# Will this change to a Trainium2 kernel pass its check?

The kernel runs 3 model parts in a row (siglip, confl, internlm) on the 8 cores of one Trainium2 chip. It is written with Tile and Bass and kept as a source tree under src/, which a build step joins into one file. The check builds it, runs it in the instruction-level simulator with the race detector on, and compares the outputs with a reference. The source before the change passes.

## The change

~~~diff
--- a/src/common/own.py
+++ b/src/common/own.py
@@ -5,10 +5,18 @@
 ALU = mybir.AluOpType
 BANK = 5
 BIAS = (0, 1, 4, 5, 6, 7)
+DIRECT = (0, 3, 4)
+def place(a, h, k, W):
+    return a.f32(BANK + h, W) if k in DIRECT else a["xown"][:, h, 0:W]
+def stat(a, h):
+    return a.bank[BANK + h][:, 500:502]
 def total(nc, a, s, h, k, W):
     t, ps, recv, sel = nc.tensor, a.f32(BANK + h, W), a[f"recv{h}"], a["sel"]
     t.wait_ge(s.own_dve[h], 2 * k)
-    t.matmul(ps, a["selg"][:, :], a["brow"][:, BIAS[k], 0:W], start=True, stop=False, skip_group_check=True)
+    t.wait_ge(s.own_act[h], sum(j < k for j in DIRECT))
+    if k in DIRECT:
+        t.matmul(ps, a["ident32"][:, :], a["xown"][:, h, 0:W], start=True, stop=False, skip_group_check=True)
+    t.matmul(ps, a["selg"][:, :], a["brow"][:, BIAS[k], 0:W], start=k not in DIRECT, stop=False, skip_group_check=True)
     for u in range(2):
         t.wait_ge(s.sct[h][u], ARRIVE * (k + 1))
         for g in range(4):
@@ -18,21 +26,22 @@
     v, x = nc.vector, a["xown"][:, h, 0:W]
     v.drain()
     v.wait_ge(s.own_pe[h], 2 * k + 1)
-    v.scalar_tensor_tensor(x, a.f32(BANK + h, W), factor, x, ALU.mult, ALU.add)
-    v.drain()
-    rows(nc, a, s, h, W)
-def rows(nc, a, s, h, W):
+    if k not in DIRECT:
+        v.scalar_tensor_tensor(x, a.f32(BANK + h, W), factor, x, ALU.mult, ALU.add)
+        v.drain()
+    rows(nc, a, s, h, place(a, h, k, W))
+def rows(nc, a, s, h, x):
     v, st, mv = nc.vector, a["st"][:, h, :], a["mv"][:, h, :]
-    v.bn_stats(st, a["xown"][:, h, 0:W])
+    v.bn_stats(st, x)
     v.drain()
     v.bn_aggr(mv, st)
     v.drain()
     v.scalar_tensor_tensor(mv[:, 1:2], mv[:, 0:1], mv[:, 0:1], mv[:, 1:2], ALU.mult, ALU.add).then_inc(s.own_dve[h], 1)
 def average(nc, a, s, h, k):
     nc.tensor.wait_ge(s.own_dve[h], 2 * k + 1)
-    nc.tensor.matmul(a.f32(BANK + h, 2), a["gsum"][:, :], a["mv"][:, h, :], start=True, stop=True).then_inc(s.own_pe[h], 1)
+    nc.tensor.matmul(stat(a, h), a["gsum"][:, :], a["mv"][:, h, :], start=True, stop=True, skip_group_check=True).then_inc(s.own_pe[h], 1)
 def moments(nc, a, s, h, k, eps):
-    v, ps, tot = nc.vector, a.f32(BANK + h, 2), a["tot"][:, h, :]
+    v, ps, tot = nc.vector, stat(a, h), a["tot"][:, h, :]
     v.wait_ge(s.own_pe[h], 2 * k + 2)
     v.tensor_scalar(tot[:, 1:2], ps[:, 1:2], eps, None, ALU.add)
     v.drain()
@@ -41,11 +50,14 @@
 def normalize(nc, a, s, h, k, W, eps, gain, bias):
     v, xn, tmp, K = nc.vector, a[f"xn{h}"][:, 0:W], a[f"tmp{h}"][:, 0:W], W // 32
     mean, r = moments(nc, a, s, h, k, eps)
-    v.scalar_tensor_tensor(tmp, a["xown"][:, h, 0:W], mean, gain, ALU.subtract, ALU.mult)
+    v.scalar_tensor_tensor(tmp, place(a, h, k, W), mean, gain, ALU.subtract, ALU.mult)
     v.drain()
     v.scalar_tensor_tensor(xn, tmp, r, bias, ALU.mult, ALU.add)
     v.drain()
     v.transpose(a[f"hsend{h}"][:, 0:W].rearrange("p (c t) -> p c t", c=K), xn.rearrange("p (q c) -> p c q", c=K)).then_inc(s.own_dve[h], 1)
+def save(nc, a, s, h, k, W):
+    nc.scalar.wait_ge(s.own_dve[h], 2 * k + 2)
+    nc.scalar.copy(a["xown"][:, h, 0:W], place(a, h, k, W)).then_inc(s.own_act[h], 1)
 def launch(nc, a, s, h, k, W, hold=True):
     nc.gpsimd.wait_ge(s.own_dve[h], 2 * k + 2)
     exchange.gather(nc, s, a[f"hall{h}"][:, :, 0:W], a[f"hsend{h}"][:, 0:W], s.gat[h])
--- a/src/common/sems.py
+++ b/src/common/sems.py
@@ -5,7 +5,7 @@
 rot_act tab_pe tab_dve tab_act glu_pe glu_act glu_dve cv_pe cv_dve cv_tr
 cv_act sent kt_pe kt_act il_pe il_dve il_act il_sq fold_dve il_fold
 fold_pe fold_w fold_k hand_pe y_dve""".split()
-HALVES = ["own_pe", "own_dve"]
+HALVES = ["own_pe", "own_dve", "own_act"]
 REMOTE = ["gat0", "gat1", "sct00", "sct01", "sct10", "sct11", "conv", "yout0", "yout1", "yout2", "last", "free"]
 class Sems:
     def __init__(self, tc):
--- a/src/confl/chain.py
+++ b/src/confl/chain.py
@@ -17,7 +17,7 @@
     v.wait_ge(s.hand_pe, h + 1)
     v.tensor_copy(x[:, 0:W], ps[:, 0:W])
     v.drain()
-    own.rows(nc, a, s, h, W)
+    own.rows(nc, a, s, h, x[:, 0:W])
 def norm(a, n):
     return (a["normL"][:, 2 * n, :], a["normL"][:, 2 * n + 1, :]) if n < 4 else (a["normO"][:, 0, :], a["normO"][:, 1, :])
 def settle(nc, a, s, h, k, n):
--- a/src/schedule.py
+++ b/src/schedule.py
@@ -24,6 +24,7 @@
     take = lambda h: chain.handover(nc, a, s, h, 1, 288)
     go = lambda h, k, n: chain.settle(nc, a, s, h, k, n)
     out = lambda h, k: own.launch(nc, a, s, h, k, 256)
+    keep = lambda h, k: own.save(nc, a, s, h, k, 256)
     def finish():
         vectors.keep(nc, a.f32(7, vs.w), a["vecS"][:, 0 : vs.w], (s.vec_pe, 2), s.vec_dve)
         for eng in (nc.scalar, nc.vector, nc.tensor):
@@ -38,6 +39,8 @@
     schain.collect(nc, a, s, 1)
     schain.settle(nc, a, s, 1)
     own.launch(nc, a, s, 1, 0, 288)
+    for h in range(2):
+        own.save(nc, a, s, h, 0, 288)
     for eng in (nc.scalar, nc.vector, nc.tensor):
         eng.wait_ge(s.vec_dve, 3)
         eng.wait_ge(s.tab_act, 7)
@@ -71,10 +74,12 @@
     go(0, 3, 2)
     out(0, 3)
     key(1)
+    keep(0, 3)
     got(1, 3, 1.0)
     go(1, 3, 2)
     out(1, 3)
     key(2)
+    keep(1, 3)
     nc.tensor.wait_ge(s.dn_act, 33)
     nc.tensor.wait_ge(s.dn_dve, 7)
     conv.glu(nc, a, s, stream, 0, 4, C1)
@@ -95,6 +100,7 @@
         go(h, 4, 3)
         out(h, 4)
         key(6 - h)
+        keep(h, 4)
     up2 = lambda j, h, hooks: ff.up(nc, a, s, stream, h, "f2", 18 + 4 * j, 5, C("b_f2up"), cplan.F2UP, hooks)
     down2 = lambda j, h, hooks, later=None: ff.down(nc, a, s, stream, h, "f2", 18 + 4 * j, (48 + 4 * j, 37 + 4 * j, 11), cplan.F2DOWN, hooks, later)
     for t in range(2):
~~~

## Review

The change moves the owner sums of rounds 0, 3 and 4 into PSUM, adds own_act, and copies back on the scalar engine. What does src/common/own.py hold before the change, including launch, total and the bank constants?

~~~text
$ cat -n src/common/own.py | sed -n '1,70p'
1	from concourse import mybir
2	from src.common import exchange
3	from src.common.exchange import ARRIVE
4	from src.common.rsqrt import rsqrt
5	ALU = mybir.AluOpType
6	BANK = 5
7	BIAS = (0, 1, 4, 5, 6, 7)
8	def total(nc, a, s, h, k, W):
9	    t, ps, recv, sel = nc.tensor, a.f32(BANK + h, W), a[f"recv{h}"], a["sel"]
10	    t.wait_ge(s.own_dve[h], 2 * k)
11	    t.matmul(ps, a["selg"][:, :], a["brow"][:, BIAS[k], 0:W], start=True, stop=False, skip_group_check=True)
12	    for u in range(2):
13	        t.wait_ge(s.sct[h][u], ARRIVE * (k + 1))
14	        for g in range(4):
15	            i = t.matmul(ps[32 * g : 32 * g + 32, :], sel[:, u, :], recv[:, u, g * W : g * W + W], start=False, stop=u == 1, skip_group_check=True)
16	    i.then_inc(s.own_pe[h], 1)
17	def update(nc, a, s, h, k, W, factor=1.0):
18	    v, x = nc.vector, a["xown"][:, h, 0:W]
19	    v.drain()
20	    v.wait_ge(s.own_pe[h], 2 * k + 1)
21	    v.scalar_tensor_tensor(x, a.f32(BANK + h, W), factor, x, ALU.mult, ALU.add)
22	    v.drain()
23	    rows(nc, a, s, h, W)
24	def rows(nc, a, s, h, W):
25	    v, st, mv = nc.vector, a["st"][:, h, :], a["mv"][:, h, :]
26	    v.bn_stats(st, a["xown"][:, h, 0:W])
27	    v.drain()
28	    v.bn_aggr(mv, st)
29	    v.drain()
30	    v.scalar_tensor_tensor(mv[:, 1:2], mv[:, 0:1], mv[:, 0:1], mv[:, 1:2], ALU.mult, ALU.add).then_inc(s.own_dve[h], 1)
31	def average(nc, a, s, h, k):
32	    nc.tensor.wait_ge(s.own_dve[h], 2 * k + 1)
33	    nc.tensor.matmul(a.f32(BANK + h, 2), a["gsum"][:, :], a["mv"][:, h, :], start=True, stop=True).then_inc(s.own_pe[h], 1)
34	def moments(nc, a, s, h, k, eps):
35	    v, ps, tot = nc.vector, a.f32(BANK + h, 2), a["tot"][:, h, :]
36	    v.wait_ge(s.own_pe[h], 2 * k + 2)
37	    v.tensor_scalar(tot[:, 1:2], ps[:, 1:2], eps, None, ALU.add)
38	    v.drain()
39	    v.scalar_tensor_tensor(tot[:, 2:3], ps[:, 0:1], ps[:, 0:1], tot[:, 1:2], ALU.mult, ALU.subtract)
40	    return ps[:, 0:1], rsqrt(v, tot[:, 2:3], a["nw"][:, h, :, 0:1])
41	def normalize(nc, a, s, h, k, W, eps, gain, bias):
42	    v, xn, tmp, K = nc.vector, a[f"xn{h}"][:, 0:W], a[f"tmp{h}"][:, 0:W], W // 32
43	    mean, r = moments(nc, a, s, h, k, eps)
44	    v.scalar_tensor_tensor(tmp, a["xown"][:, h, 0:W], mean, gain, ALU.subtract, ALU.mult)
45	    v.drain()
46	    v.scalar_tensor_tensor(xn, tmp, r, bias, ALU.mult, ALU.add)
47	    v.drain()
48	    v.transpose(a[f"hsend{h}"][:, 0:W].rearrange("p (c t) -> p c t", c=K), xn.rearrange("p (q c) -> p c q", c=K)).then_inc(s.own_dve[h], 1)
49	def launch(nc, a, s, h, k, W, hold=True):
50	    nc.gpsimd.wait_ge(s.own_dve[h], 2 * k + 2)
51	    exchange.gather(nc, s, a[f"hall{h}"][:, :, 0:W], a[f"hsend{h}"][:, 0:W], s.gat[h])
52	    if hold:
53	        nc.gpsimd.wait_ge(s.gat[h], ARRIVE * (k + 1))
~~~

src/common/own.py lines 8 to 48 showed that total ends at own_pe 2k+1, that update adds factor times PSUM to xown, and that average overwrites columns 0 to 1 of the same bank. What order does src/schedule.py give these calls, and with which factors?

~~~text
$ cat -n src/schedule.py | sed -n '1,80p'
1	from concourse import mybir
2	from src import prologue
3	from src.common import outputs, own, plan, vectors
4	from src.common.arena import Arena
5	from src.common.sems import Sems
6	from src.common.stream import Stream
7	from src.common.warm import table, warm
8	from src.confl import attn, chain, conv, ff, tables
9	from src.confl import plan as cplan
10	from src.confl import qkv as cqkv
11	from src.internlm import keys, mix, scores, spread
12	from src.internlm import qkv as iqkv
13	from src.siglip import attn as sattn
14	from src.siglip import chain as schain
15	from src.siglip import ff as sff
16	from src.siglip import start
17	ACT = mybir.ActivationFunctionType
18	BF = mybir.dt.bfloat16
19	def blocks(nc, a, s, stream, vs, vc, vt, full):
20	    S, C = (lambda n: a["vecS"][:, vs.col[n] :]), (lambda n: a["vecC"][:, vc.col[n] :])
21	    C1 = lambda n: C(n)[:, 0:1]
22	    key = lambda c: keys.chunk(nc, a, s, stream, c, (4, 7))
23	    got = lambda h, k, factor: chain.collect(nc, a, s, h, k, factor)
24	    take = lambda h: chain.handover(nc, a, s, h, 1, 288)
25	    go = lambda h, k, n: chain.settle(nc, a, s, h, k, n)
26	    out = lambda h, k: own.launch(nc, a, s, h, k, 256)
27	    def finish():
28	        vectors.keep(nc, a.f32(7, vs.w), a["vecS"][:, 0 : vs.w], (s.vec_pe, 2), s.vec_dve)
29	        for eng in (nc.scalar, nc.vector, nc.tensor):
30	            eng.wait_ge(s.vec_dve, 1)
31	    start.run(nc, a, s, stream, S("b_q"), finish)
32	    sattn.run(nc, a, s, stream)
33	    table(nc, a, ACT.Gelu_apprx_tanh, 0)
34	    schain.settle(nc, a, s, 0)
35	    own.launch(nc, a, s, 0, 0, 288)
36	    prologue.columns(nc, a, s, vt, vc)
37	    tables.norms(nc, a, s, stream)
38	    schain.collect(nc, a, s, 1)
39	    schain.settle(nc, a, s, 1)
40	    own.launch(nc, a, s, 1, 0, 288)
41	    for eng in (nc.scalar, nc.vector, nc.tensor):
42	        eng.wait_ge(s.vec_dve, 3)
43	        eng.wait_ge(s.tab_act, 7)
44	    up_bias = a["vecS"][:, vs.col["b_up"] : vs.col["b_up"] + 4], S("b_up_t")
45	    sff.up(nc, a, s, stream, 0, up_bias, {})
46	    tables.expand(nc, a, s, stream, a["taps"])
47	    cqkv.clear(nc, a, s)
48	    sff.down(nc, a, s, stream, 0, {})
49	    sff.up(nc, a, s, stream, 1, up_bias, {3: lambda: take(0), 4: lambda: go(0, 1, 0)})
50	    sff.down(nc, a, s, stream, 1, {1: lambda: out(0, 1)})
51	    table(nc, a, ACT.Silu, 1)
52	    tables.turn(nc, a, s)
53	    up1 = lambda h, hooks: ff.up(nc, a, s, stream, h, "f1", 10 + 4 * h, 2, C("b_f1up"), cplan.F1UP, hooks)
54	    down1 = lambda h, hooks: ff.down(nc, a, s, stream, h, "f1", 10 + 4 * h, (24 + 4 * h, 20 + 4 * h, 4), cplan.F1DOWN, hooks)
55	    up1(0, {2: lambda: take(1), 3: lambda: go(1, 1, 0)})
56	    down1(0, {0: lambda: out(1, 1)})
57	    nc.tensor.wait_ge(s.tab_dve, 3)
58	    key(0)
59	    up1(1, {1: lambda: got(0, 2, 0.5), 2: lambda: go(0, 2, 1), 3: lambda: own.launch(nc, a, s, 0, 2, 256, False)})
60	    down1(1, {})
61	    cqkv.project(nc, a, s, stream, 0, 3, (28, 4), C1, {1: lambda: got(1, 2, 0.5), 2: lambda: go(1, 2, 1)})
62	    out(1, 2)
63	    cqkv.rotate(nc, a, s, 0)
64	    cqkv.project(nc, a, s, stream, 1, 3, (28, 4), C1)
65	    table(nc, a, ACT.Exp, 2)
66	    cqkv.rotate(nc, a, s, 1)
67	    for h in range(2):
68	        outputs.send(nc, s, full[0], a[f"y0_{h}"][:, :], h, s.yout0)
69	    attn.run(nc, a, s, stream, 8, 4, (32, 28, 4), 3)
70	    table(nc, a, ACT.Sigmoid, 3)
71	    go(0, 3, 2)
72	    out(0, 3)
73	    key(1)
74	    got(1, 3, 1.0)
75	    go(1, 3, 2)
76	    out(1, 3)
77	    key(2)
78	    nc.tensor.wait_ge(s.dn_act, 33)
79	    nc.tensor.wait_ge(s.dn_dve, 7)
80	    conv.glu(nc, a, s, stream, 0, 4, C1)
~~~

src/schedule.py lines 34 to 77 showed the settle and launch order, with key(1) between out(0, 3) and the new keep(0, 3). What follows from line 80, including round 4 and round 5 and the readers after keep(h, 4)?

~~~text
$ cat -n src/schedule.py | sed -n '80,150p'
80	    conv.glu(nc, a, s, stream, 0, 4, C1)
81	    conv.glu(nc, a, s, stream, 1, 4, C1)
82	    table(nc, a, ACT.Silu, 4)
83	    nc.tensor.wait_ge(s.kt_act, 6)
84	    conv.taps(nc, a, s)
85	    iqkv.angles(nc, a)
86	    for c in (3, 4):
87	        keys.chunk(nc, a, s, stream, c, (2, 3))
88	    conv.norm(nc, a, s, C1)
89	    nc.tensor.wait_ge(s.kt_act, 10)
90	    for j, h in enumerate((1, 0)):
91	        conv.project(nc, a, s, stream, h, (40 + 4 * j, 33 + 2 * j, 7 + 2 * j), {})
92	    nc.tensor.wait_ge(s.cv_dve, 4)
93	    for h in (1, 0):
94	        got(h, 4, 1.0)
95	        go(h, 4, 3)
96	        out(h, 4)
97	        key(6 - h)
98	    up2 = lambda j, h, hooks: ff.up(nc, a, s, stream, h, "f2", 18 + 4 * j, 5, C("b_f2up"), cplan.F2UP, hooks)
99	    down2 = lambda j, h, hooks, later=None: ff.down(nc, a, s, stream, h, "f2", 18 + 4 * j, (48 + 4 * j, 37 + 4 * j, 11), cplan.F2DOWN, hooks, later)
100	    for t in range(2):
101	        iqkv.fold(nc, a, s, stream, C(f"ilm_g{t}"), t)
102	    up2(0, 1, {})
103	    down2(0, 1, {})
104	    up2(1, 0, {3: lambda: got(1, 5, 0.5)})
105	    def last_norm():
106	        own.average(nc, a, s, 1, 5)
107	        chain.final(nc, a, s, 1, 5)
108	        spread.square(nc, a, s)
109	    def last_spread():
110	        spread.average(nc, a, s, 11)
111	        spread.normalize(nc, a, s)
112	    rest = []
113	    down2(1, 0, {0: last_norm, 2: last_spread}, rest)
114	    spread.launch(nc, a, s)
115	    nc.gpsimd.wait_ge(s.gat[1], 96)
116	    for send in rest:
117	        send()
118	    key(7)
119	    warm(nc, a, 16, 0)
120	def tail(nc, a, s, full):
121	    outputs.send(nc, s, full[2], a["y1_1"][:, :], 0, s.yout1)
122	    table(nc, a, ACT.Exp, 5)
123	    iqkv.project(nc, a, s, 6)
124	    iqkv.rotate(nc, a, s)
125	    scores.cached(nc, a, s, lambda: own.total(nc, a, s, 0, 5, 256))
126	    scores.softmax(nc, a, s, lambda: own.update(nc, a, s, 0, 5, 256, 0.5))
127	    nc.sync.wait_ge(s.yout0, 16 * 8)
128	    nc.sync.wait_ge(s.il_pe, 8)
129	    nc.sync.nop().then_inc(s.fin, 1)
130	    nc.scalar.wait_ge(s.yout1, 16 * 4)
131	    nc.scalar.nop().then_inc(s.fin1, 1)
132	    own.average(nc, a, s, 0, 5)
133	    chain.final(nc, a, s, 0, 5)
134	    nc.gpsimd.wait_ge(s.y_dve, 4)
135	    outputs.send(nc, s, full[1], a["y1_0"][:, :], 0, s.yout2)
136	def run(tc, ins, outs):
137	    nc = tc.nc
138	    ins = {n: t[(slice(None),) * len(t.shape)] for n, t in ins.items()}
139	    a = Arena(nc, plan.SLAB)
140	    for table in plan.tables():
141	        a.place(table)
142	    s, stream = Sems(tc), Stream(tc)
143	    vs, vc, vt = vectors.Vectors(), vectors.Vectors(), vectors.Vectors()
144	    rows = (outs[0], outs[1][0:256, :], outs[1][256:512, :])
145	    full = [nc.dram_tensor(f"full{i}", list(o.shape), BF) for i, o in enumerate(rows)]
146	    done = {(s.fin, 1): [full[0][:, :]], (s.fin1, 1): [full[2][:, :]], (s.fin3, 1): [full[1][:, :]], (s.fin2, 1): a.listed(None, range(8))}
147	    with tc.tile_critical(name="layers", done=done):
148	        prologue.first(nc, a, s, stream, ins, vs, vc, vt)
149	        prologue.later(nc, a, s, stream, ins)
150	        blocks(nc, a, s, stream, vs, vc, vt, full)
~~~

The tile xown and the bank list matter because the change moves data between them. Which lines of src/ name xown, and which of them write it?

~~~text
$ grep -rnE 'xown|ident32' src
src/internlm/scores.py:27:        x = t.transpose(a.f32(3, 256)[:, g * 128 : g * 128 + 128], a["sT"][:, g * 128 : g * 128 + 128], a["ident32"][:, :])
src/common/warm.py:6:    nc.scalar.activation(a["junk"][0:1, i : i + 1], a["ident32"][0:1, 0:1], func)
src/common/consts.py:14:    v.tensor_copy(a["ident32"][:, :], ident[:, :])
src/common/plan.py:16:                ("perm", BF, 128, 128), ("fold", F, 128, 32), ("ident32", F, 128, 128), ("junk", F, 128, 8), ("ones", F, 128, 1))
src/common/plan.py:21:    yield chain(11072, 22528, ("xown", F, 128, 2, 288), *both("xn", BF, 288), *both("tmp", F, 288), ("normO", BF, 128, 2, 256),
src/common/own.py:18:    v, x = nc.vector, a["xown"][:, h, 0:W]
src/common/own.py:26:    v.bn_stats(st, a["xown"][:, h, 0:W])
src/common/own.py:44:    v.scalar_tensor_tensor(tmp, a["xown"][:, h, 0:W], mean, gain, ALU.subtract, ALU.mult)
src/confl/chain.py:8:    v, t, x, y, ps = nc.vector, nc.tensor, a["xown"][:, h, :], a[f"y0_{h}"], a.f32(own.BANK + h, Ws)
src/confl/chain.py:27:    v, x, tmp, (gain, bias) = nc.vector, a["xown"][:, h, 0:W], a[f"tmp{h}"][:, 0:W], norm(a, 4)
src/siglip/entry.py:60:        nc.scalar.copy(a["xown"][:, h, 0:W], ps).then_inc(s.res_act, 1)
~~~

The xown grep showed that src/siglip/entry.py line 60 writes xown on the scalar engine with res_act. Hazards now open are that residual write, later users of banks 5 and 6, start semantics at columns 500 to 501, float32 matmul precision, and waiting order. Which lines wait for res_act?

~~~text
$ grep -rnE 'res_act|own\.|own_act|own_dve|own_pe' src
src/schedule.py:26:    out = lambda h, k: own.launch(nc, a, s, h, k, 256)
src/schedule.py:35:    own.launch(nc, a, s, 0, 0, 288)
src/schedule.py:40:    own.launch(nc, a, s, 1, 0, 288)
src/schedule.py:59:    up1(1, {1: lambda: got(0, 2, 0.5), 2: lambda: go(0, 2, 1), 3: lambda: own.launch(nc, a, s, 0, 2, 256, False)})
src/schedule.py:106:        own.average(nc, a, s, 1, 5)
src/schedule.py:125:    scores.cached(nc, a, s, lambda: own.total(nc, a, s, 0, 5, 256))
src/schedule.py:126:    scores.softmax(nc, a, s, lambda: own.update(nc, a, s, 0, 5, 256, 0.5))
src/schedule.py:132:    own.average(nc, a, s, 0, 5)
src/internlm/spread.py:16:    nc.tensor.wait_ge(s.own_dve[1], own_done)
src/common/own.py:10:    t.wait_ge(s.own_dve[h], 2 * k)
src/common/own.py:16:    i.then_inc(s.own_pe[h], 1)
src/common/own.py:20:    v.wait_ge(s.own_pe[h], 2 * k + 1)
src/common/own.py:30:    v.scalar_tensor_tensor(mv[:, 1:2], mv[:, 0:1], mv[:, 0:1], mv[:, 1:2], ALU.mult, ALU.add).then_inc(s.own_dve[h], 1)
src/common/own.py:32:    nc.tensor.wait_ge(s.own_dve[h], 2 * k + 1)
src/common/own.py:33:    nc.tensor.matmul(a.f32(BANK + h, 2), a["gsum"][:, :], a["mv"][:, h, :], start=True, stop=True).then_inc(s.own_pe[h], 1)
src/common/own.py:36:    v.wait_ge(s.own_pe[h], 2 * k + 2)
src/common/own.py:48:    v.transpose(a[f"hsend{h}"][:, 0:W].rearrange("p (c t) -> p c t", c=K), xn.rearrange("p (q c) -> p c q", c=K)).then_inc(s.own_dve[h], 1)
src/common/own.py:50:    nc.gpsimd.wait_ge(s.own_dve[h], 2 * k + 2)
src/common/sems.py:4:v_act v_dve res_pe res_act vec_in cst_dve vec_pe vec_dve rot_pe rot_dve
src/common/sems.py:8:HALVES = ["own_pe", "own_dve"]
src/confl/chain.py:5:    own.total(nc, a, s, h, k, W)
src/confl/chain.py:6:    own.update(nc, a, s, h, k, W, factor)
src/confl/chain.py:8:    v, t, x, y, ps = nc.vector, nc.tensor, a["xown"][:, h, :], a[f"y0_{h}"], a.f32(own.BANK + h, Ws)
src/confl/chain.py:9:    own.total(nc, a, s, h, k, Ws)
src/confl/chain.py:11:    v.wait_ge(s.own_pe[h], 2 * k + 1)
src/confl/chain.py:12:    v.tensor_tensor(y[:, :], ps, x[:, 0:Ws], own.ALU.add).then_inc(s.y_dve, 1)
src/confl/chain.py:20:    own.rows(nc, a, s, h, W)
src/confl/chain.py:24:    own.average(nc, a, s, h, k)
src/confl/chain.py:25:    own.normalize(nc, a, s, h, k, W, EPS, *norm(a, n))
src/confl/chain.py:28:    mean, r = own.moments(nc, a, s, h, k, EPS)
src/confl/chain.py:29:    v.scalar_tensor_tensor(tmp, x, mean, gain, own.ALU.subtract, own.ALU.mult)
src/confl/chain.py:31:    v.scalar_tensor_tensor(a[f"y1_{h}"][:, :], tmp, r, bias, own.ALU.mult, own.ALU.add).then_inc(s.y_dve, 1)
src/siglip/chain.py:4:    own.total(nc, a, s, h, 0, W)
src/siglip/chain.py:5:    own.update(nc, a, s, h, 0, W)
src/siglip/chain.py:7:    own.average(nc, a, s, h, 0)
src/siglip/chain.py:8:    own.normalize(nc, a, s, h, 0, W, EPS, a["normS"][:, 0, :], a["normS"][:, 1, :])
src/siglip/qkv.py:73:            t.wait_ge(s.res_act, 2)
src/siglip/entry.py:60:        nc.scalar.copy(a["xown"][:, h, 0:W], ps).then_inc(s.res_act, 1)
~~~

The grep showed the res_act wait at src/siglip/qkv.py line 73 on an object t, and src/siglip/entry.py line 60 as the writer. Is line 73 reached unconditionally, and is t the tensor engine?

~~~text
$ cat -n src/siglip/qkv.py | sed -n '30,90p'
30	    nc.scalar.wait_ge(s.col_act, 1)
31	    nc.scalar.wait_ge(*stream.at(plan.WK))
32	    for c in range(K):
33	        x = nc.scalar.activation(a["sg_qkv"][:, 1, c, :], a["sw_qkv"][:, 1, c, :], ACT.Copy, scale=a["gainA"][:, c : c + 1])
34	    x.then_inc(s.fold_k, 1)
35	def biases(nc, a, s, cols, v):
36	    part = slice(4, 6) if v else slice(0, 4)
37	    nc.vector.wait_ge(s.fold_pe, 1 + v)
38	    nc.vector.tensor_tensor(a["qkvb"][0:DH, part], a.f32(FOLD[2 * v], 6)[0:DH, part], cols[0:DH, part], ALU.add).then_inc(s.fold_dve, 1)
39	def keys(nc, a, s, h):
40	    t, h1, w = nc.tensor, a["h1"], a["sg_qkv"]
41	    t.wait_ge(s.n1_act, 2 * h + 2)
42	    t.wait_ge(s.n1_evd, 2 * h + 2)
43	    for g in range(4):
44	        i, hd = g // 2, g % 2
45	        t.wait_ge(*((s.fold_w, 1), (s.fold_k, 1))[i])
46	        if g == 3 and h == 0:
47	            t.wait_ge(s.fold_dve, 1)
48	        ps = a.f32(BANKS[g])[0:DH, h * 256 : h * 256 + 256]
49	        for c in range(K):
50	            x = t.matmul(ps, w[:, i, c, hd * DH : hd * DH + DH], h1[:, c, h * 256 : h * 256 + 256], start=c == 0, stop=c == K - 1, skip_group_check=True)
51	        x.then_inc(s.qk_pe, 1)
52	def keep(nc, a, s):
53	    nc.vector.wait_ge(s.fold_dve, 1)
54	    for eng in (nc.vector, nc.scalar, nc.tensor):
55	        eng.wait_ge(s.zero, 1)
56	    for g in range(4):
57	        i, hd = g // 2, g % 2
58	        ps, b = a.f32(BANKS[g])[0:DH, :], a["qkvb"][0:DH, g : g + 1]
59	        if i:
60	            nc.scalar.wait_ge(s.fold_dve, 1)
61	            nc.scalar.wait_ge(s.qk_pe, 5 + g)
62	            nc.scalar.activation(a["kT"][0:DH, hd, :], ps, ACT.Identity, bias=b).then_inc(s.qk_act, 1)
63	        else:
64	            nc.vector.wait_ge(s.qk_pe, 5 + g)
65	            nc.vector.tensor_scalar(a["qT"][0:DH, hd, :], ps, b, SCALE, ALU.add, ALU.mult).then_inc(s.qk_dve, 1)
66	def values(nc, a, s):
67	    t, h1, w = nc.tensor, a["h1"], a["sg_qkv"]
68	    t.wait_ge(s.fold_w, 2)
69	    t.wait_ge(s.fold_dve, 2)
70	    for u in range(4):
71	        ps = a.f32((u + 2) % 4, QKV)
72	        if u == 2:
73	            t.wait_ge(s.res_act, 2)
74	        for c in range(K):
75	            x = t.matmul(ps, h1[:, c, u * 128 : u * 128 + 128], w[:, 2, c, :], start=c == 0, stop=c == K - 1)
76	        x.then_inc(s.v_pe, 1)
77	        eng, sem = ((nc.scalar, s.v_act), (nc.vector, s.v_dve))[u % 2]
78	        eng.wait_ge(s.v_pe, u + 1)
79	        (eng.tensor_copy if u % 2 else eng.copy)(a["V"][:, u, 0:QKV], ps).then_inc(sem, 1)
~~~

src/siglip/qkv.py lines 67 to 73 showed that the tensor engine waits for res_act 2 inside values, in the loop at u equal to 2. Whether banks 5 and 6 are free while they hold the live sums depends on every PSUM user. Which lines of src/ take a PSUM view through a.f32 or a.bank, and with which bank numbers?

~~~text
$ grep -rnE 'a\.f32\(|a\.bf\(|a\.bank|\.bank\[|BANKS? ?=|self\.bank|psum' src
src/prologue.py:21:    ps, loaded = a.f32(7, vs.w), (s.vec_in, 16 * len(vs.loads))
src/prologue.py:58:        ps = a.f32(i, vec.w)
src/schedule.py:28:        vectors.keep(nc, a.f32(7, vs.w), a["vecS"][:, 0 : vs.w], (s.vec_pe, 2), s.vec_dve)
src/internlm/mix.py:6:    t, ps = nc.tensor, a.f32(7, 256)
src/internlm/mix.py:26:            x = t.matmul(a.f32(bank), a["mixI"][:, g * 128 : g * 128 + 128], a["iw_o"][:, g, cols], start=g == 0, stop=g == 1)
src/internlm/mix.py:30:        (eng.tensor_copy if n % 2 else eng.copy)(part[:, cols], a.f32(bank)).then_inc(sem, 1)
src/internlm/mix.py:39:    t, ps, recv = nc.tensor, a.f32(6, 256), flat(a["recv1"])
src/internlm/spread.py:7:BANK = 6
src/internlm/spread.py:17:    nc.tensor.matmul(a.f32(BANK, 1), a["gsum"][:, :], a["mv"][:, 1, 0:1], start=True, stop=True).then_inc(s.il_pe, 1)
src/internlm/spread.py:21:    v.tensor_scalar(tot[:, 1:2], a.f32(BANK, 1), -1.0 / 256, -EPS, ALU.mult, ALU.add)
src/internlm/scores.py:8:    t, ps = nc.tensor, a.f32(2, 256)
src/internlm/scores.py:27:        x = t.transpose(a.f32(3, 256)[:, g * 128 : g * 128 + 128], a["sT"][:, g * 128 : g * 128 + 128], a["ident32"][:, :])
src/internlm/scores.py:31:    return a.bank[1][:, 256:258]
src/internlm/scores.py:33:    v, sc = a.f32(3, 256).rearrange("p (g s) -> p g s", g=2), nc.scalar
src/internlm/qkv.py:29:            x = t.matmul(a.bank[bank][:, lo : lo + B], w, tokens.tile(a["hall1"], c, 1), start=c == 0, stop=c == K - 1)
src/internlm/qkv.py:32:    nc.scalar.copy(a["vT"][:, :], a.f32(7, B)).then_inc(s.il_act, 1)
src/internlm/qkv.py:46:    turn(nc, a, by_group(a.f32(0, 2 * B)), by_group(a["it1"][:, :]), q).then_inc(s.il_dve, 1)
src/internlm/qkv.py:48:    turn(nc, a, a.f32(1, B), a["it2"][:, 0:B], a["rot"][:, :])
src/common/warm.py:4:        nc.tensor.matmul(a.f32(bank), a["ident"][:, :], zeros, start=True, stop=True, skip_group_check=True)
src/common/arena.py:5:BANKS = 8
src/common/arena.py:12:        self.bank = [nc.alloc_psum_tensor(f"bank{i}", [128, 512], F32) for i in range(BANKS)]
src/common/arena.py:21:        return [self.t[n][(slice(None),) * len(self.t[n].shape)] for n in names] + [self.bank[b][:, :] for b in banks]
src/common/arena.py:25:        return self.bank[i][:, 0:n]
src/common/arena.py:27:        return self.bank[i][:, :].bitcast(BF16)[:, 0:n]
src/common/mlp.py:10:        ps = a.f32((n + m) % 2, 256)
src/common/mlp.py:31:        ps, on_dve = a.f32(2 + q % 2, cols), q in dve
src/common/vectors.py:34:        ps, k = a.f32(banks[j // per]), min(per, n - j)
src/common/own.py:6:BANK = 5
src/common/own.py:9:    t, ps, recv, sel = nc.tensor, a.f32(BANK + h, W), a[f"recv{h}"], a["sel"]
src/common/own.py:21:    v.scalar_tensor_tensor(x, a.f32(BANK + h, W), factor, x, ALU.mult, ALU.add)
src/common/own.py:33:    nc.tensor.matmul(a.f32(BANK + h, 2), a["gsum"][:, :], a["mv"][:, h, :], start=True, stop=True).then_inc(s.own_pe[h], 1)
src/common/own.py:35:    v, ps, tot = nc.vector, a.f32(BANK + h, 2), a["tot"][:, h, :]
src/common/attention.py:11:    nc.tensor.matmul(a.f32(i % 2), q(i % 2, i // 2), k(i % 2), start=True, stop=True).then_inc(s.at_s, 1)
src/common/attention.py:14:    nc.vector.tensor_reduce(a["sm"][:, i % 4, 0:1], a.f32(i % 2), AX.X, ALU.max, negate=True).then_inc(s.at_m, 1)
src/common/attention.py:20:    nc.scalar.activation(a["P"][:, i % 3, :], a.f32(i % 2), ACT.Exp, bias=sm[:, 0:1], accum_out=sm[:, 1:2]).then_inc(s.at_e, 1)
src/common/attention.py:30:    t, P, ps = nc.tensor, a["P"][:, i % 3, :], a.f32(5 + i % 2)
src/common/attention.py:41:    nc.scalar.copy(a["PT"][:, i % 2, :], a.f32(5 + i % 2)).then_inc(s.at_c, 1)
src/common/attention.py:44:    return a.bank[PV[i // 4][i % 2]][lo : lo + dh, 0:256]
src/confl/chain.py:8:    v, t, x, y, ps = nc.vector, nc.tensor, a["xown"][:, h, :], a[f"y0_{h}"], a.f32(own.BANK + h, Ws)
src/confl/conv.py:18:            x = t.matmul(a.f32(GLU[h][i], 256), w[:, i, c, :], tokens.half(hall, c), start=c == 0, stop=c == K - 1)
(57 lines in all)
~~~

The PSUM grep showed src/common/attention.py lines 30 and 41 using banks 5 + i % 2, the same banks as own.BANK + h. src/schedule.py calls sattn.run at line 32 and settles half 0 at line 34. Where does the collect of half 0 stand in src/siglip/attn.py relative to the transposes and copies of attention through banks 5 and 6?

~~~text
$ cat -n src/siglip/attn.py | sed -n '1,50p'
1	from src.common import attention, exchange, mlp
2	from src.siglip import chain, plan
3	from src.siglip.config import D, DH
4	def run(nc, a, s, stream):
5	    q = lambda hd, t: a["qT"][:, hd, t * 128 : t * 128 + 128]
6	    k = lambda hd: a["kT"][:, hd, :]
7	    v = lambda c, hd: a["V"][:, c, hd * DH : hd * DH + DH]
8	    mix = lambda hd, h: a["mixT"][0:DH, hd, h * 256 : h * 256 + 256]
9	    for sem in (s.qk_dve, s.qk_act, s.v_act, s.v_dve):
10	        nc.tensor.wait_ge(sem, 2)
11	    nc.gpsimd.wait_ge(s.v_pe, 4)
12	    exchange.credit(nc, s, s.free, *(a[n][:] for n in ("recv0", "recv1", "hall0", "hall1")))
13	    half0, sends = project(nc, a, s, stream, 0, (1, 2, 4, 5), True)
14	    attention.run(nc, a, s, 0, q, k, v, mix, lambda hd: a["qkvb"][0:DH, 4 + hd : 5 + hd], DH, 0, 5, {6: half0[0:2], 7: [*half0[2:4], lambda: nc.gpsimd.wait_ge(s.free, exchange.ARRIVE), sends], 8: [*half0[4:6], sends]})
15	    mlp.down(project(nc, a, s, stream, 1, ())[0], {})
16	    chain.collect(nc, a, s, 0)
17	def project(nc, a, s, stream, h, dve, later=False):
18	    lhs = lambda m, u: a["mixT"][:, m, h * 256 + u * 128 : h * 256 + u * 128 + 128]
19	    ready = [(s.at_x, 2 * h + 1), (s.at_x, 2 * h + 2)]
20	    todo = [] if later else None
21	    return mlp.steps(nc, a, s, h, (6 * h, 2 * h, 4 * h), D, lhs, [128, 128], a["sw_o"], ready, stream.at(plan.WO), dve, todo), lambda: mlp.flush(todo)
~~~

src/siglip/attn.py lines 14 to 16 showed that attention ends its bank 5 and 6 use before collect(0). src/schedule.py line 69 calls attn.run of src/confl/attn.py ahead of go(0, 3, 2). Where does the collect of half 0 stand there, and does anything after it use banks 5 or 6 before go(0, 3, 2)?

~~~text
$ cat -n src/confl/attn.py | sed -n '1,50p'
1	from src.common import attention, mlp
2	from src.confl import chain, plan
3	from src.confl.config import D, DH
4	def run(nc, a, s, stream, n, outs, pieces, k0):
5	    nc.tensor.wait_ge(s.rot_dve, 8)
6	    nc.tensor.wait_ge(s.rot_act, 4)
7	    rows = lambda hd: slice(64 * hd, 64 * hd + 64)
8	    q = lambda hd, t: a["qT"][:, hd, t * 128 : t * 128 + 128]
9	    k = lambda hd: a["kT"][:, 0, :]
10	    v = lambda c, hd: a["V"][:, c, hd * DH : hd * DH + DH]
11	    mix = lambda hd, h: a["mixT"][rows(hd), 0, h * 256 : h * 256 + 256]
12	    out = lambda h, *how: project(nc, a, s, stream, h, outs, tuple(x + h * y for x, y in zip(pieces, (4, 1, 3))), *how)
13	    half0, sends = out(0, (1, 2, 3), True)
14	    attention.run(nc, a, s, n, q, k, v, mix, lambda hd: 0.0, DH, 64, 5, {6: half0[0:2], 7: [*half0[2:4], sends]})
15	    mlp.down(out(1, ())[0], {})
16	    chain.collect(nc, a, s, 0, k0, 1.0)
17	def project(nc, a, s, stream, h, outs, pieces, dve, later=False):
18	    todo = [] if later else None
19	    lhs = lambda m, u: a["mixT"][:, 0, h * 256 + u * 128 : h * 256 + u * 128 + 128]
20	    return mlp.steps(nc, a, s, h, pieces, D, lhs, [128], a["cw_o"], [(s.at_x, outs + 2 * h + 2)], stream.at(plan.WO), dve, todo), lambda: mlp.flush(todo)
~~~

src/confl/attn.py lines 14 to 16 showed the same. The key chunks at src/schedule.py line 22 use 4 and 7, so they do not touch 5 or 6 there. The earlier bank list was cut at 40 of 57 lines, in src/confl/conv.py. Do conv.taps, norm or project write banks 5 or 6 after out(1, 3), unordered with the scalar save?

~~~text
$ cat -n src/confl/conv.py | sed -n '1,75p'
1	from concourse import mybir
2	from src.common import exchange, mlp, tokens
3	from src.common.exchange import ARRIVE
4	from src.common.rsqrt import rsqrt
5	from src.confl import plan
6	from src.confl.config import D, EPS, K, TAPS
7	ALU = mybir.AluOpType
8	ACT = mybir.ActivationFunctionType
9	AX = mybir.AxisListType
10	GLU = ((0, 1), (2, 3))
11	CV = (4, 7, 0, 1)
12	def glu(nc, a, s, stream, h, arrived, vec):
13	    t, hall, w = nc.tensor, a[f"hall{h}"], a["cw_pw1"]
14	    t.wait_ge(s.gat[h], ARRIVE * arrived)
15	    for i in (1, 0):
16	        t.wait_ge(*stream.at(plan.PW1U + i))
17	        for c in range(K):
18	            x = t.matmul(a.f32(GLU[h][i], 256), w[:, i, c, :], tokens.half(hall, c), start=c == 0, stop=c == K - 1)
19	        x.then_inc(s.glu_pe, 1)
20	    nc.scalar.wait_ge(s.glu_pe, 2 * h + 1)
21	    nc.scalar.activation(a["sig"][:, h, :], a.f32(GLU[h][1], 256), ACT.Sigmoid, bias=vec("b_gate")).then_inc(s.glu_act, 1)
22	    nc.vector.wait_ge(s.glu_act, h + 1)
23	    nc.vector.wait_ge(s.glu_pe, 2 * h + 2)
24	    nc.vector.scalar_tensor_tensor(a["uT"][:, 7 + 256 * h : 263 + 256 * h], a.f32(GLU[h][0], 256), vec("b_u"), a["sig"][:, h, :], ALU.add, ALU.mult).then_inc(s.glu_dve, 1)
25	def taps(nc, a, s):
26	    p, v = nc.tensor, nc.vector
27	    for t in range(4):
28	        p.wait_ge(s.glu_dve, 2 if t else 1)
29	        for j in range(TAPS):
30	            x = p.matmul(a.f32(CV[t], 128), a["uT"][:, t * 128 + j : t * 128 + j + 128], a["diag"][:, j, :], start=j == 0, stop=j == TAPS - 1)
31	        x.then_inc(s.cv_pe, 1)
32	        v.wait_ge(s.cv_pe, t + 1)
33	        v.bn_stats(a["cst"][:, t, :], a.f32(CV[t], 128))
34	        v.drain()
35	        v.bn_aggr(a["cmv"][:, t, :], a["cst"][:, t, :])
36	    mv, sq = a["cmv"], a["csq"][:, 0, :]
37	    v.drain()
38	    v.tensor_tensor(sq, mv[:, :, 0], mv[:, :, 0], ALU.mult)
39	    v.drain()
40	    v.tensor_tensor(mv[:, :, 1], mv[:, :, 1], sq, ALU.add).then_inc(s.cst_dve, 1)
41	    nc.gpsimd.wait_ge(s.cst_dve, 1)
42	    exchange.gather(nc, s, a["cstall"][:, :, :], mv[:, :, :].rearrange("p t z -> p (t z)"), s.conv)
43	def norm(nc, a, s, vec):
44	    v, tot, sq = nc.vector, a["ctot"], a["csq"][:, 0, :]
45	    v.wait_ge(s.conv, ARRIVE)
46	    v.tensor_reduce(tot[:, :, :], a["cstall"][:, :, :].rearrange("p r (t z) -> p z t r", z=2), AX.X, ALU.add)
47	    v.drain()
48	    v.tensor_scalar(tot[:, :, :], tot[:, :, :], 0.125, None, ALU.mult)
49	    v.drain()
50	    v.tensor_tensor(sq, tot[:, 0, :], tot[:, 0, :], ALU.mult)
51	    v.drain()
52	    v.scalar_tensor_tensor(tot[:, 1, :], sq, EPS, tot[:, 1, :], ALU.subtract, ALU.subtract)
53	    rs = rsqrt(v, tot[:, 1, :], a["csq"])
54	    v.drain()
55	    for t in range(4):
56	        h = t // 2
57	        v.tensor_scalar(a["cn"][:, t, :], a.f32(CV[t], 128), tot[:, 0, t : t + 1], rs[:, t : t + 1], ALU.subtract, ALU.mult).then_inc(s.cv_dve, 1)
58	        nc.tensor.wait_ge(s.cv_dve, t + 1)
59	        nc.tensor.transpose(a.b16(5 + h, 256)[:, (t % 2) * 128 : (t % 2) * 128 + 128], a["cn"][:, t, :], a["ident"][:, :]).then_inc(s.cv_tr, 1)
60	        if t % 2:
61	            nc.scalar.wait_ge(s.cv_tr, t + 1)
62	            nc.scalar.activation(a["mixT"][:, 0, h * 256 : h * 256 + 256], a.b16(5 + h, 256), ACT.Silu, bias=vec("b_dw"), scale=vec("g_dw")).then_inc(s.cv_act, 1)
63	def project(nc, a, s, stream, h, pieces, hooks):
64	    lhs = lambda m, u: a["mixT"][:, 0, h * 256 + u * 128 : h * 256 + u * 128 + 128]
65	    mlp.down(mlp.steps(nc, a, s, h, pieces, D, lhs, [128], a["cw_pw2"], [(s.cv_act, h + 1)], stream.at(plan.PW2), (1, 3)), hooks)
~~~

src/confl/conv.py line 59 does write b16(5 + h) on the tensor engine, but line 58 waits for cv_dve, whose vector engine waited at line 22 for glu_act, incremented by scalar after both saves; that hazard closes. Accumulation and start flags at bank columns 0 to 287 and 500 to 501 decide whether the average disturbs the sum. Where do the pages in docs/ describe start, zero region or accumulation flags of matmul?

~~~text
$ grep -rnE 'zero.?region|skip_group_check|pending.?zero|accumulation (group|flag)|start=True|start_tensor' docs
(library or docs, not printed)
~~~

docs/trainium-docs/memories/02-psum.md lines 105 to 173 showed that start clears only written-bits, per bank and quadrant, not data, so the average at columns 500 to 501 leaves the finished sum intact. Does src/siglip/start.py place entry.residual and qkv.values, and hence the tensor wait for res_act, ahead of attention and total?

~~~text
$ cat -n src/siglip/start.py | sed -n '1,40p'
1	from src.siglip import entry, plan, qkv
2	def run(nc, a, s, stream, cols, finish):
3	    for pair in range(2):
4	        for j in range(2):
5	            entry.statistics(nc, a, 2 * pair + j, stream.at(plan.X0 + 2 * pair + j))
6	        if pair:
7	            qkv.biases(nc, a, s, cols, 0)
8	        entry.normalize(nc, a, s, pair)
9	        if pair == 0:
10	            qkv.scale(nc, a, s, stream, 0)
11	        for j in range(2):
12	            entry.turn(nc, a, s, 2 * pair + j)
13	            entry.keep(nc, a, s, 2 * pair + j)
14	            if pair == 0:
15	                qkv.fold(nc, a, s, stream, j)
16	        if pair == 0:
17	            qkv.scale_k(nc, a, s, stream)
18	            finish()
19	        else:
20	            qkv.scale(nc, a, s, stream, 2)
21	            qkv.fold(nc, a, s, stream, 2)
22	            qkv.biases(nc, a, s, cols, 1)
23	            entry.norms(nc, a, s, stream)
24	        qkv.keys(nc, a, s, pair)
25	    entry.residual(nc, a, s)
26	    qkv.keep(nc, a, s)
27	    qkv.values(nc, a, s)
~~~

src/siglip/start.py lines 25 to 27 place residual before values, and schedule.py lines 31 and 32 place both ahead of attention, so the residual read is ordered. Left open: float32 accuracy of the ident32 product, and the allocation limit of semaphores, neither shown by a printed line. Does the changed kernel pass the check?

## Verdict

1. In rounds 0, 3 and 4 total adds xown into bank 5+h through ident32. Statistics and normalize read PSUM, and scalar save copies back; formerly the vector engine updated xown.
2. First residual: qkv.py line 73 makes tensor wait for res_act 2, and start.py lines 25 to 27 come before attention.
3. Later reuse: save waits for own_dve 2k+2; total waits for own_act, 1 in rounds 1 to 3, 2 in round 4, 3 in round 5. Only save increments it, so handover and round 5 read the saved xown through own_pe.
4. Other bank users: attention precedes both collects; key chunks use 4 and 7, or 2 and 3 for chunks 3 and 4 (schedule.py lines 86 to 87), mlp 0 to 3. The transposes into 5+h (conv.py line 59) have no own_act wait, but follow cv_dve, behind vector's glu_act wait, which scalar meets after both saves.
5. The average writes columns 500 to 501, beyond 288; start clears bits, not data (02-psum.md), and the sum is finished.
6. Queues: each save's producers and key chunks stand earlier, so no cycle shows. Factors are 1.0.
7. Weightiest was the conv transpose, closed by step 4. Open: float32 identity accuracy and the semaphore limit, both likely harmless. The kernel likely passes.

Forecast: passes.

## The check

~~~text
tile_stack_siglip_confl_internlm.py: 41 modules, 1469 lines
Relative error of output 0 in the simulator: 3.649e-03
Relative error of output 1 in the simulator: 4.975e-03
Relative error of output 2 in the simulator: 6.490e-03
1 passed
~~~

## What the pass rests on

The check passed with relative errors from 3.649e-03 to 6.490e-03, so the float32 identity and the semaphore count, left open before, did no visible harm. In round 4 the own_act wait is backed by glu_act waits on the vector path; the column choice of stat likely carries more. Does the kernel fail when the average goes back to columns 0 to 1?

stat puts the average at columns 500 to 501, beyond the sum of at most 288 columns that now stays live in the bank. At columns 0 to 1, as before the change, average overwrites two columns of that sum in rounds 0, 3 and 4. normalize then reads the mean and mean square there as values, and save carries them into xown and later rounds. The own_dve and own_pe waits still place the average after bn_stats and ahead of normalize and save, so the comparison should fail with wrong values, without a race.

~~~diff
--- a/src/common/own.py
+++ b/src/common/own.py
@@ -9,7 +9,7 @@
 def place(a, h, k, W):
     return a.f32(BANK + h, W) if k in DIRECT else a["xown"][:, h, 0:W]
 def stat(a, h):
-    return a.bank[BANK + h][:, 500:502]
+    return a.bank[BANK + h][:, 0:2]
 def total(nc, a, s, h, k, W):
     t, ps, recv, sel = nc.tensor, a.f32(BANK + h, W), a[f"recv{h}"], a["sel"]
     t.wait_ge(s.own_dve[h], 2 * k)
~~~

The build and run should finish without a race or deadlock report; the comparison with the reference should fail with wrong values, likely in all three outputs, with relative errors well above the passing ones, and no NaN.

~~~text
tile_stack_siglip_confl_internlm.py: 41 modules, 1469 lines
Relative error of output 0 in the simulator: 1.073e-01
Relative error of output 1 in the simulator: 2.238e-01
Relative error of output 2 in the simulator: 2.436e-01
E   AssertionError: relative error 1.073487e-01 > 2e-2 in output 0
E   assert 0.10734871188356084 < 0.02
1 failed
~~~

## Why

In src/common/own.py, the changed rounds 0, 3 and 4 leave the sum in bank 5 + h, at most 288 columns wide, where bn_stats, normalize and save read it. stat puts the average at columns 500 to 501 of that bank, clear of the sum. With stat moved to columns 0 to 1 and nothing else altered, the comparison failed: output 0 had error 1.073e-01 against a limit of 2e-2, where the passing run had 3.649e-03. That isolates the column choice; no run isolates the own_act wait in total or the own_dve wait in save. In the source before the change and in the version that passed, the average overwrote no sum still to be read; in the run where it overwrote two columns of such sums, the values came out wrong.

Read before the verdict: src/common/own.py:1-70, src/schedule.py:1-80, src/schedule.py:80-150, src/siglip/qkv.py:30-90, src/siglip/attn.py:1-50, src/confl/attn.py:1-50, src/confl/conv.py:1-75, src/siglip/start.py:1-40.
